# Will this change to a Trainium2 kernel pass its check?

The kernel runs 3 model parts in a row (eva02, sana, gemma270) on the 8 cores of one Trainium2 chip. It is written with Tile and Bass and kept as a source tree under src/, which a build step joins into one file. The check builds it, runs it in the instruction-level simulator with the race detector on, and compares the outputs with a reference. The source before the change passes.

## The change

~~~diff
--- a/src/eva02/attend.py
+++ b/src/eva02/attend.py
@@ -1,5 +1,5 @@
 from concourse import mybir
-from src.eva02 import peaks, qkv, rope
+from src.eva02 import norm_in, peaks, qkv, rope
 OP = mybir.AluOpType
 ACT = mybir.ActivationFunctionType
 SUMS = 7
@@ -57,29 +57,36 @@
     copy = m.nc.scalar.copy if lane is m.act else m.nc.vector.tensor_copy
     L.mixT_at.append(lane.mark(copy(L.mixT[:, tiles[0] * 128 : tiles[-1] * 128 + 128], ps)))
     m.bank_free(L.mixT_at[-1], bank)
-def run(m, L):
-    peaks.whole(m, L, 0, (0, 2))
-    peaks.half(m, L, 1, 0, (4, 5))
-    for tile in range(4):
-        qkv.project_v(m, L, tile)
+def run(m, L, biases):
+    peaks.half(m, L, 0, 0, (0, 1))
+    qkv.project_v(m, L, 0)
+    peaks.half(m, L, 0, 1, (4, 5))
+    peaks.join(m, L, 0)
+    norm_in.weight_parts(m, L, "v", biases, 3)
+    qkv.project_v(m, L, 1)
+    peaks.half(m, L, 1, 0, (0, 1))
+    norm_in.turn_weight_parts(m, L, "v", 6, m.act)
+    qkv.project_v(m, L, 2, 3)
+    peaks.half(m, L, 1, 1, (4, 5))
+    peaks.move(m, L, 0, 6, True, m.act)
+    qkv.correct_v(m, L, 0)
+    scores(m, L, 0)
     qkv.keep_v(m, L, 0, m.act)
+    rope.products(m, L, "q", 0, 1, 256, 512)
     qkv.project(m, L, "q", 4, 5)
-    peaks.half(m, L, 1, 1, (0, 1))
+    peaks.join(m, L, 1)
+    rope.combine(m, L, "q", 0, 4, m.act, 256, 512)
     qkv.project(m, L, "q", 6, 7)
     qkv.correct(m, L, "q", 1)
     rope.products_beside(m, L, "q", 1, 0)
-    peaks.move(m, L, 0, 4, True, m.act)
-    scores(m, L, 0)
-    peaks.join(m, L, 1)
     peaks.half(m, L, 2, 0, (5, 4))
-    for tile in (4, 5):
-        qkv.project_v(m, L, tile)
+    qkv.project_v(m, L, 4, 5)
     scores(m, L, 1)
     values(m, L, 0)
     peaks.move(m, L, 1, SUMS, False, m.act)
     peaks.half(m, L, 2, 1)
-    for tile in (6, 7):
-        qkv.project_v(m, L, tile)
+    qkv.project_v(m, L, 6, 7)
+    qkv.correct_v(m, L, 1)
     qkv.keep_v(m, L, 1, m.dve)
     scores(m, L, 2)
     values(m, L, 1)
--- a/src/eva02/layer.py
+++ b/src/eva02/layer.py
@@ -18,59 +18,60 @@
         setattr(L, name, {})
     L.bank_turn = -1
     L.p_at, L.p_free = [None] * 3, [None] * 3
-def projections(m, L, cols, strided):
+def projections(m, L, biases, strided):
     act, dve, pool = m.act, m.dve, m.pool
     warm.keep(m, 7, 6, m.const["hot_at"])
     norm_in.stats(m, L, 0, 1)
-    norm_in.scale(m, L, "k", dve, strided)
+    norm_in.scale(m, L, "k", dve, strided, range(4))
+    norm_in.scale(m, L, "k", pool, strided, range(4, 8))
     for tile, count in enumerate((8, 1, 2)):
         norm_in.turn(m, L, tile, act)
+        if tile == 1:
+            biases.turn(6)
         warm.keep(m, 7, count)
     norm_in.stats(m, L, 2, 3)
+    norm_in.turn(m, L, 3, act)
     qkv.project(m, L, "k", 0, 1)
     norm_in.scale(m, L, "q", pool, strided)
-    norm_in.turn(m, L, 3, act)
+    norm_in.turn(m, L, 4, act)
     qkv.project(m, L, "k", 2)
     norm_in.join(m, L, 0)
     norm_in.stats(m, L, 4)
-    norm_in.turn(m, L, 4, act)
+    norm_in.turn(m, L, 5, act)
     qkv.project(m, L, "k", 3)
     norm_in.token_parts(m, L, 0)
-    rope.over_std(m, L, 0, dve)
-    norm_in.stats(m, L, 5, 6, 7)
-    norm_in.turn_token_parts(m, L, 0, 6, act)
-    norm_in.turn(m, L, 5, act)
+    rope.over_std(m, L, 0, pool)
+    norm_in.turn(m, L, 6, act)
+    qkv.project(m, L, "k", 4)
+    norm_in.turn(m, L, 7, act)
+    norm_in.stats(m, L, 5)
+    norm_in.turn_token_parts(m, L, 0, 7, act)
+    qkv.project(m, L, "k", 5)
+    norm_in.weight_sums(m, L, "qk", strided, 6)
+    norm_in.weight_parts(m, L, "qk", biases, 6)
+    qkv.project(m, L, "k", 6)
+    norm_in.turn_weight_parts(m, L, "qk", 2, act)
+    norm_in.stats(m, L, 6, 7)
+    norm_in.scale(m, L, "v", pool, strided)
     rope.tables(m, L, 0, (6, 7), (act, act))
-    qkv.project(m, L, "k", 4)
-    norm_in.turn(m, L, 6, act)
-    qkv.project(m, L, "k", 5)
-    norm_in.turn(m, L, 7, act)
+    qkv.correct(m, L, "k", 0)
+    qkv.project(m, L, "q", 0, 1, 2, 3)
+    qkv.correct(m, L, "q", 0)
+    qkv.project(m, L, "k", 7)
     norm_in.join(m, L, 1)
-    norm_in.scale(m, L, "v", pool, strided)
-    norm_in.weight_sums(m, L, "qk", strided, 7)
-    cols.turn(6)
-    qkv.project(m, L, "k", 6)
+    rope.products(m, L, "q", 0, 1, 0, 256)
     norm_in.token_parts(m, L, 1)
     rope.over_std(m, L, 1, dve)
-    qkv.project(m, L, "k", 7)
     norm_in.turn_token_parts(m, L, 1, 6, act)
-    norm_in.weight_parts(m, L, "qk", cols, 7)
-    qkv.project(m, L, "q", 0, 1)
-    norm_in.turn_weight_parts(m, L, "qk", 1, act)
-    qkv.correct(m, L, "k", 0)
+    qkv.correct(m, L, "k", 1)
+    rope.combine(m, L, "q", 0, 7, act, 0, 256)
+    rope.tables(m, L, 1, (0, 1), (act, act))
     rope.products(m, L, "k", 0, 0)
-    rope.tables(m, L, 1, (2, 0), (act, act))
-    qkv.project(m, L, "q", 2, 3)
-    qkv.correct(m, L, "q", 0)
-    qkv.correct(m, L, "k", 1)
-    rope.products(m, L, "q", 0, 1)
-    norm_in.weight_sums(m, L, "v", strided, 7)
     rope.combine(m, L, "k", 0, 3, act)
-    rope.products(m, L, "k", 1, 2)
-    norm_in.weight_parts(m, L, "v", cols, 7)
-    rope.combine(m, L, "q", 0, 5, act)
-    rope.combine(m, L, "k", 1, 4, act)
-    norm_in.turn_weight_parts(m, L, "v", 7, act)
+    for a, bank in ((0, 6), (256, 4)):
+        rope.products(m, L, "k", 1, 2, a, a + 256)
+        rope.combine(m, L, "k", 1, bank, act, a, a + 256)
+    norm_in.weight_sums(m, L, "v", strided, 3)
     m.preload("Exp")
 def rest(m, L, cols, rows, with_piece, beside_norm, at_end):
     clear_old(m, L)
--- a/src/eva02/peaks.py
+++ b/src/eva02/peaks.py
@@ -15,15 +15,6 @@
         q, k = (L.arm[n][rows(h), :] for n in "qk")
         inst = m.nc.tensor.matmul(m.psum.bank(bank), q[:, tile * 128 : (tile + 1) * 128], k[:, half * 512 : half * 512 + 512], start=True, stop=True)
     L.scored[tile, half] = m.pe.mark(inst)
-def whole(m, L, tile, pairs):
-    for half in range(2):
-        score(m, L, tile, half, [pair + half for pair in pairs])
-    m.dve.wait(L.filled)
-    for h, pair in enumerate(pairs):
-        m.dve.wait(L.scored[tile, 1])
-        src = m.psum.banks(pair, 2).rearrange("p a b -> p (a b)")
-        L.rounded[tile] = m.dve.mark(m.nc.vector.tensor_reduce(L.spread[:, tile, 64 * h : 64 * h + 1], src, X, OP.max))
-        m.bank_free(L.rounded[tile], pair, pair + 1)
 def half(m, L, tile, half, banks=None):
     banks = banks or [next_bank(L), next_bank(L)]
     score(m, L, tile, half, banks)
--- a/src/eva02/qkv.py
+++ b/src/eva02/qkv.py
@@ -2,7 +2,7 @@
 from src.eva02 import norm_in
 OP = mybir.AluOpType
 ACT = mybir.ActivationFunctionType
-BANKS = {("k", 0): 3, ("k", 1): 4, ("q", 0): 5, ("q", 1): 6}
+BANKS = {("k", 0): 3, ("k", 1): 4, ("q", 0): 5, ("q", 1): 2}
 def project(m, L, n, *tiles):
     for tile in tiles:
         g, i = divmod(tile, 4)
@@ -16,15 +16,21 @@
     m.pe.wait(L.ax_at[g], L.aw_at[n])
     at, i = slice(g * 512, (g + 1) * 512), norm_in.NAMES.index(n)
     L.raw_at[n, g] = m.pe.mark(m.nc.tensor.matmul(m.psum.bank(BANKS[n, g]), L.aw[:, i, :], L.ax[:, at], start=False, stop=True, skip_group_check=True))
-def project_v(m, L, tile):
-    bank, at = 7 - tile // 4, slice(tile * 128, (tile + 1) * 128)
-    if tile % 4 == 0:
-        m.bank_wait(bank)
-    m.pe.wait(L.xT_at[tile], L.wg_at["v"], L.ax_at[tile // 4], L.aw_at["v"])
-    out = m.psum.bank(bank)[:, (tile % 4) * 128 : (tile % 4 + 1) * 128]
-    for k in range(8):
-        m.nc.tensor.matmul(out, L.xT[:, k, at], L.wg["v"][:, k, :], start=k == 0, stop=False)
-    L.v_done = m.pe.mark(m.nc.tensor.matmul(out, L.ax[:, at], L.aw[:, 2, :], start=False, stop=True))
+def project_v(m, L, *tiles):
+    for tile in tiles:
+        bank, at = 7 - tile // 4, slice(tile * 128, (tile + 1) * 128)
+        if tile % 4 == 0:
+            m.bank_wait(bank)
+        m.pe.wait(L.xT_at[tile], L.wg_at["v"])
+        out = m.psum.bank(bank)[:, (tile % 4) * 128 : (tile % 4 + 1) * 128]
+        for k in range(8):
+            m.nc.tensor.matmul(out, L.xT[:, k, at], L.wg["v"][:, k, :], start=tile % 4 + k == 0, stop=False, skip_group_check=True)
+def correct_v(m, L, g):
+    m.pe.wait(L.ax_at[g], L.aw_at["v"])
+    for tile in range(4 * g, 4 * g + 4):
+        out = m.psum.bank(7 - g)[:, (tile % 4) * 128 : (tile % 4 + 1) * 128]
+        inst = m.nc.tensor.matmul(out, L.ax[:, tile * 128 : (tile + 1) * 128], L.aw[:, 2, :], start=False, stop=True, skip_group_check=True)
+    L.v_done = m.pe.mark(inst)
 def keep_v(m, L, g, lane):
     lane.wait(L.v_done, L.va_ones, L.rstd_at[g])
     bank, tiles = 7 - g, range(4 * g, 4 * g + 4)
--- a/src/eva02/rope.py
+++ b/src/eva02/rope.py
@@ -21,13 +21,14 @@
         lane.wait(m.pe.mark(inst))
         L.tables_at[g].append(lane.mark(copy(L.trigT[:, i, g * 512 : (g + 1) * 512], m.psum.bank(bank))))
         m.bank_free(L.tables_at[g][-1], bank)
-def products(m, L, n, g, slot):
+def products(m, L, n, g, slot, a=0, b=512):
     v, dve = m.nc.vector, m.dve
-    dve.wait(L.raw_at[n, g], L.tables_at[g], L.turn_free.get(slot))
-    x = m.psum.bank(BANKS[n, g]).unsqueeze(1).to_broadcast([128, 2, 512])
-    done = dve.mark(v.tensor_tensor(L.t[:, slot, :, :], x, L.trigT[:, :, g * 512 : (g + 1) * 512], OP.mult))
+    dve.wait(L.raw_at[n, g], L.tables_at[g], L.turn_free.get(slot) if a == 0 else None)
+    x = m.psum.bank(BANKS[n, g])[:, a:b].unsqueeze(1).to_broadcast([128, 2, b - a])
+    done = dve.mark(v.tensor_tensor(L.t[:, slot, :, a:b], x, L.trigT[:, :, g * 512 + a : g * 512 + b], OP.mult))
     L.products_at[n, g] = (slot, done)
-    m.bank_free(done, BANKS[n, g])
+    if b == 512:
+        m.bank_free(done, BANKS[n, g])
 def products_beside(m, L, n, g, slot):
     at, g_ = slice(g * 512, (g + 1) * 512), m.nc.gpsimd
     m.act.wait(L.raw_at[n, g])
@@ -38,15 +39,15 @@
     for i in range(2):
         done = m.pool.mark(g_.tensor_tensor(L.t[:, slot, i, :], x, L.trigT[:, i, at], OP.mult))
     L.products_at[n, g] = (slot, done)
-def combine(m, L, n, g, bank, lane):
-    at, t = slice(g * 512, (g + 1) * 512), m.nc.tensor
+def combine(m, L, n, g, bank, lane, a=0, b=512):
+    t, out = m.nc.tensor, m.psum.bank(bank)[:, 0 : b - a]
     slot, done = L.products_at[n, g]
     m.pe.wait(done, m.const["eye_at"])
     m.bank_wait(bank)
-    t.matmul(m.psum.bank(bank), m.const["eye"], L.t[:, slot, 0, :], start=True, stop=False)
-    summed = L.turn_free[slot] = m.pe.mark(t.matmul(m.psum.bank(bank), m.const["swap"], L.t[:, slot, 1, :], start=False, stop=True))
+    t.matmul(out, m.const["eye"], L.t[:, slot, 0, a:b], start=True, stop=False)
+    summed = L.turn_free[slot] = m.pe.mark(t.matmul(out, m.const["swap"], L.t[:, slot, 1, a:b], start=False, stop=True))
     lane.wait(summed)
     copy = m.nc.scalar.copy if lane is m.act else m.nc.vector.tensor_copy
-    L.arm_at[n, g] = lane.mark(copy(L.arm[n][:, at], m.psum.bank(bank)))
+    L.arm_at[n, g] = lane.mark(copy(L.arm[n][:, g * 512 + a : g * 512 + b], out))
     m.bank_free(L.arm_at[n, g], bank)
 
--- a/src/schedule.py
+++ b/src/schedule.py
@@ -10,7 +10,8 @@
 from src.gemma270.plan import Plan as GemmaPlan, cols as gemma_cols, load_cache, loads as gemma_loads
 from src.sana import layer as sana, norm_in, qkv as sana_qkv
 from src.sana.plan import Plan as SanaPlan, loads as sana_loads
-EVA_COLS = [("eva02_g_m", 8), ("eva02_b_m", 8), ("eva02_g_hid", 11), ("eva02_b_hid", 11), ("eva02_b_q", 1), ("eva02_b_k", 1), ("eva02_b_v", 1)]
+EVA_COLS = [("eva02_g_m", 8), ("eva02_b_m", 8), ("eva02_g_hid", 11), ("eva02_b_hid", 11)]
+BIASES = [("eva02_b_q", 1), ("eva02_b_k", 1), ("eva02_b_v", 1)]
 SANA_COLS = [("sana_g_a", 9), ("sana_b_a", 9), ("sana_g_m", 9), ("sana_b_m", 9), ("sana_b_q", 9), ("sana_b_mup", 12)]
 ROWS = [("eva02_b_gate", 0, 0), ("sana_b_o", 0, 1344), ("eva02_b_up", 32, 0), ("sana_b_mdown", 32, 1344)]
 ROWS += [("sana_b_k", 64, 0), ("sana_b_v", 64, 1152), ("eva02_b_o", 96, 0), ("eva02_b_down", 96, 1024)]
@@ -32,6 +33,7 @@
     G = GemmaPlan(m, S.y)
     shelf = Shelf(m.sbuf, "c", "const")
     consts.place(m, shelf)
+    biases = consts.Columns(m, shelf, "b", BIASES)
     cols = consts.Columns(m, shelf, "e", EVA_COLS)
     scols = consts.Columns(m, shelf, "s", SANA_COLS)
     gcols = consts.Columns(m, shelf, "g", gemma_cols())
@@ -43,6 +45,8 @@
     with m.section("eva02_sana"):
         consts.load(m, m.act)
         tokens.load_all(m, E, lambda: strided.load(m.sp))
+        biases.clear()
+        biases.load(m.act)
         consts.build(m)
         for x in (cols, scols, gcols):
             x.clear()
@@ -50,9 +54,9 @@
         eva02.begin(m, E)
         eva02.fill(m, E)
         rows.clear()
-        eva02.projections(m, E, cols, strided)
+        eva02.projections(m, E, biases, strided)
         hello = m.exchange.hello(E.arm_at["k", 1])
-        attend.run(m, E)
+        attend.run(m, E, biases)
         m.preload("Sqrt")
         small = [lambda: rows.load(m.sp, ROWS), lambda: scols.load(m.sp), lambda: gcols.load(m.sp), lambda: tokens.load_own(m, E)]
         for load, upto in zip(small, ("e_gate0", "e_up0", "e_gate1", "e_up1")):
@@ -63,6 +67,7 @@
         load_cache(m, G, "v", [], [0])
         m.sp.wait(hello)
         project.trade(m, E, rows, lambda: turn_keys((0, 1), (3, 6), m.dve, m.act)())
+        cols.turn(7)
         scols.turn(4)
         gcols.turn(5)
         m.sp.wait(m.exchange.sent["mix"])
~~~

## Review

The diff splits combine for q and k into column ranges, and each call overwrites L.arm_at[n, g]. The scoring code in src/eva02/peaks.py, whose function whole is removed, reads L.arm. Which waits does score take before it reads L.arm, and how do half, join and move use banks and L.spread?

~~~text
$ cat -n src/eva02/peaks.py | sed -n '1,75p'
1	from concourse import mybir
2	OP = mybir.AluOpType
3	X = mybir.AxisListType.X
4	BANKS = (4, 5, 6)
5	def rows(h):
6	    return slice(64 * h, 64 * h + 64)
7	def next_bank(L):
8	    L.bank_turn = getattr(L, "bank_turn", -1) + 1
9	    return BANKS[L.bank_turn % len(BANKS)]
10	def score(m, L, tile, half, banks):
11	    m.pe.wait(L.arm_at["q", tile // 4], L.arm_at["k", half])
12	    for bank in banks:
13	        m.bank_wait(bank)
14	    for h, bank in enumerate(banks):
15	        q, k = (L.arm[n][rows(h), :] for n in "qk")
16	        inst = m.nc.tensor.matmul(m.psum.bank(bank), q[:, tile * 128 : (tile + 1) * 128], k[:, half * 512 : half * 512 + 512], start=True, stop=True)
17	    L.scored[tile, half] = m.pe.mark(inst)
18	def whole(m, L, tile, pairs):
19	    for half in range(2):
20	        score(m, L, tile, half, [pair + half for pair in pairs])
21	    m.dve.wait(L.filled)
22	    for h, pair in enumerate(pairs):
23	        m.dve.wait(L.scored[tile, 1])
24	        src = m.psum.banks(pair, 2).rearrange("p a b -> p (a b)")
25	        L.rounded[tile] = m.dve.mark(m.nc.vector.tensor_reduce(L.spread[:, tile, 64 * h : 64 * h + 1], src, X, OP.max))
26	        m.bank_free(L.rounded[tile], pair, pair + 1)
27	def half(m, L, tile, half, banks=None):
28	    banks = banks or [next_bank(L), next_bank(L)]
29	    score(m, L, tile, half, banks)
30	    for h, bank in enumerate(banks):
31	        m.dve.wait(L.scored[tile, half])
32	        L.peak_at[tile, half] = m.dve.mark(m.nc.vector.tensor_reduce(L.peak[:, tile, h, half : half + 1], m.psum.bank(bank), X, OP.max))
33	        m.bank_free(L.peak_at[tile, half], bank)
34	def join(m, L, tile):
35	    m.dve.wait(L.peak_at[tile, 1], L.filled)
36	    first, second = L.peak[:, tile, :, 0], L.peak[:, tile, :, 1]
37	    L.rounded[tile] = m.dve.mark(m.nc.vector.tensor_tensor(L.spread[:, tile, 0:128:64], first, second, OP.max))
38	def move(m, L, tile, bank, fresh, lane):
39	    m.pe.wait(L.rounded[tile], L.filled)
40	    if fresh:
41	        m.bank_wait(bank)
42	    out = m.psum.bank(bank)[:, 384:512]
43	    lane.wait(m.pe.mark(m.nc.tensor.matmul(out, L.spread[:, tile, :], m.const["eye"], start=fresh, stop=True, skip_group_check=True)))
44	    copy = m.nc.scalar.copy if lane is m.act else m.nc.vector.tensor_copy
45	    L.row_at[tile] = lane.mark(copy(L.peaks[:, tile * 128 : (tile + 1) * 128], out))
46	    if fresh:
47	        m.bank_free(L.row_at[tile], bank)
~~~

score waits for L.arm_at of q and k, then bank_wait per bank, and half(0, 1) would take banks 4 and 5; move copies from one bank. Hazards from the diff: bank 5 keeps q columns 256 to 512 unfreed, bank 2 is new for q, v groups share a start flag, and aw_at waits move. How do project, correct and keep_v claim and read their banks?

~~~text
$ cat -n src/eva02/qkv.py | sed -n '1,50p'
1	from concourse import mybir
2	from src.eva02 import norm_in
3	OP = mybir.AluOpType
4	ACT = mybir.ActivationFunctionType
5	BANKS = {("k", 0): 3, ("k", 1): 4, ("q", 0): 5, ("q", 1): 6}
6	def project(m, L, n, *tiles):
7	    for tile in tiles:
8	        g, i = divmod(tile, 4)
9	        if i == 0:
10	            m.bank_wait(BANKS[n, g])
11	        m.pe.wait(L.xT_at[tile], L.wg_at[n])
12	        out = m.psum.bank(BANKS[n, g])[:, i * 128 : (i + 1) * 128]
13	        for k in range(8):
14	            m.nc.tensor.matmul(out, L.wg[n][:, k, :], L.xT[:, k, tile * 128 : (tile + 1) * 128], start=i + k == 0, stop=False, skip_group_check=True)
15	def correct(m, L, n, g):
16	    m.pe.wait(L.ax_at[g], L.aw_at[n])
17	    at, i = slice(g * 512, (g + 1) * 512), norm_in.NAMES.index(n)
18	    L.raw_at[n, g] = m.pe.mark(m.nc.tensor.matmul(m.psum.bank(BANKS[n, g]), L.aw[:, i, :], L.ax[:, at], start=False, stop=True, skip_group_check=True))
19	def project_v(m, L, tile):
20	    bank, at = 7 - tile // 4, slice(tile * 128, (tile + 1) * 128)
21	    if tile % 4 == 0:
22	        m.bank_wait(bank)
23	    m.pe.wait(L.xT_at[tile], L.wg_at["v"], L.ax_at[tile // 4], L.aw_at["v"])
24	    out = m.psum.bank(bank)[:, (tile % 4) * 128 : (tile % 4 + 1) * 128]
25	    for k in range(8):
26	        m.nc.tensor.matmul(out, L.xT[:, k, at], L.wg["v"][:, k, :], start=k == 0, stop=False)
27	    L.v_done = m.pe.mark(m.nc.tensor.matmul(out, L.ax[:, at], L.aw[:, 2, :], start=False, stop=True))
28	def keep_v(m, L, g, lane):
29	    lane.wait(L.v_done, L.va_ones, L.rstd_at[g])
30	    bank, tiles = 7 - g, range(4 * g, 4 * g + 4)
31	    src = m.psum.bank(bank).rearrange("p (t h e) -> p t h e", t=4, h=2)
32	    if lane is m.act:
33	        for tile in tiles:
34	            out = L.va[:, tile, :, 0:64]
35	            L.va_at[g] = m.act.mark(m.nc.scalar.activation(out, src[:, tile % 4, :, :], ACT.Identity, bias=m.const["zero"][:, 0:1], scale=L.rstd[:, tile : tile + 1]))
36	    else:
37	        over = L.rstd[:, tiles[0] : tiles[-1] + 1].unsqueeze(2).to_broadcast([128, 4, 64])
38	        for h in range(2):
39	            L.va_at[g] = lane.mark(lane.e.tensor_tensor(L.va[:, tiles[0] : tiles[-1] + 1, h, 0:64], src[:, :, h, :], over, OP.mult))
40	    m.bank_free(L.va_at[g], bank)
~~~

The diff of products frees BANKS[n, g] where b is 512, and score in src/eva02/peaks.py line 13 takes bank_wait for each bank. The second call of products for q sits behind half(0, 1) and half(1, 1) in the new run. Where are bank_wait and bank_free defined, and where does src/ call them?

~~~text
$ grep -rnE 'bank_wait|bank_free' src
src/sana/mix.py:18:        m.bank_wait(j)
src/sana/mix.py:36:        m.bank_free(mark if b == C.KT else None, 0, 1, 2, 3)
src/sana/project.py:34:        m.bank_free(L.x1_at[-1][1], bank)
src/sana/ffn.py:28:            m.bank_free(L.hidT_at[g][k], bank)
src/sana/qkv.py:23:        m.bank_free(mark, c)
src/sana/qkv.py:34:        m.bank_free(L.v_at[c], 3 + c)
src/sana/qkv.py:42:        m.bank_wait(bank)
src/sana/qkv.py:51:        m.bank_free(L.part_at, bank)
src/sana/qkv.py:62:        m.bank_free(mark, c)
src/common/turn.py:7:    m.bank_wait(bank)
src/common/turn.py:23:    m.bank_free(marks[-1], bank)
src/common/turn.py:29:    m.bank_free(mark, bank)
src/common/warm.py:3:    m.bank_wait(bank)
src/common/warm.py:6:    m.bank_free(m.pe.mark(inst), bank)
src/common/machine.py:73:    def bank_wait(self, bank):
src/common/machine.py:75:    def bank_free(self, mark, *banks):
src/common/consts.py:85:        m.bank_wait(bank)
src/common/consts.py:90:        m.bank_free(self.ready, bank)
src/common/dense.py:5:        m.bank_wait(bank)
src/common/dense.py:14:    m.bank_wait(bank)
src/common/dense.py:20:    m.bank_wait(bank)
src/common/pair.py:11:        m.bank_free(done, bank)
src/common/pair.py:24:    m.bank_free(done, bank)
src/gemma270/project.py:9:    m.bank_wait(2)
src/gemma270/project.py:20:    m.bank_free(gained, 2)
src/gemma270/rms.py:7:    m.bank_wait(bank)
src/gemma270/rms.py:11:    m.bank_free(ready, bank)
src/gemma270/rms.py:16:    m.bank_wait(bank)
src/gemma270/rms.py:21:    m.bank_free(ready, bank)
src/gemma270/ffn.py:21:        m.bank_wait(bank)
src/gemma270/ffn.py:29:    m.bank_free(done, 0)
src/gemma270/ffn.py:32:    m.bank_free(L.hid_at, 6)
src/gemma270/ffn.py:37:    m.bank_wait(7)
src/gemma270/ffn.py:44:    m.bank_free(done, 7)
src/gemma270/ffn.py:48:    m.bank_wait(3)
src/gemma270/ffn.py:55:    m.bank_wait(4)
src/gemma270/ffn.py:59:    m.bank_free(L.xrow_at, 4)
src/gemma270/ffn.py:69:    m.bank_free(gained, 3)
src/gemma270/ffn.py:72:    m.bank_wait(6)
src/gemma270/ffn.py:77:    m.bank_free(L.rows_at, 6)
(90 lines in all)
~~~

The qkv lines show that project calls bank_wait at a group's first tile, and keep_v frees bank 7 or 6 at line 40; the grep put the definitions at src/common/machine.py lines 73 and 75. Does bank_wait refuse or block a bank whose last user has not freed it, or does it wait on the latest recorded mark alone?

~~~text
$ cat -n src/common/machine.py | sed -n '20,99p'
20	        for m in marks:
21	            if isinstance(m, list):
22	                self.wait(*m)
23	            elif m is not None and m[2] in (None, self.section):
24	                sem, value, section = m
25	                key = (id(sem), section)
26	                if self.seen.get(key, 0) < value:
27	                    self.e.wait_ge(sem, value)
28	                    self.seen[key] = value
29	class Batch:
30	    def __init__(self, tc, name):
31	        self.sem = tc.alloc_semaphore(name)
32	        self.n = 0
33	    def add(self, lane, out, in_):
34	        lane.e.dma_start(out=out, in_=in_).then_inc(self.sem, 16)
35	        self.n += 16
36	    @property
37	    def all(self):
38	        return (self.sem, self.n, None)
39	class Machine:
40	    def __init__(self, tc, ins):
41	        nc = tc.nc
42	        self.tc, self.nc, self.ins = tc, nc, ins
43	        self.pe = Lane(tc, nc.tensor, "pe")
44	        self.act = Lane(tc, nc.scalar, "act")
45	        self.dve = Lane(tc, nc.vector, "dve")
46	        self.pool = Lane(tc, nc.gpsimd, "pool")
47	        self.sp = Lane(tc, nc.sync, "sp")
48	        self.lanes = (self.pe, self.act, self.dve, self.pool, self.sp)
49	        self.sbuf = arena.Sbuf(nc)
50	        self.psum = arena.Psum(nc)
51	        self.const = {}
52	        self.stream = None
53	        self.exchange = None
54	    @contextmanager
55	    def section(self, name):
56	        done = {}
57	        for lane in self.lanes:
58	            lane.enter(name)
59	        self.psum.free = [None] * 8
60	        before = {i.name for i in self.nc.all_instructions()}
61	        with self.tc.tile_critical(name=name, done=done):
62	            self.also, self.named = {}, []
63	            yield self
64	            body = [i for i in self.nc.all_instructions() if i.name not in before]
65	            mine = [*self.sbuf.touched(body), self.psum.t[:], *self.named]
66	            for lane in self.lanes[:4]:
67	                if lane.n:
68	                    done[(lane.sem, lane.n)] = mine
69	            for (sem, value, _), tensors in self.also.items():
70	                done[(sem, value)] = tensors
71	    def preload(self, function):
72	        self.nc.scalar.preload_act_table(getattr(mybir.ActivationFunctionType, function))
73	    def bank_wait(self, bank):
74	        self.pe.wait(self.psum.free[bank])
75	    def bank_free(self, mark, *banks):
76	        for b in banks:
77	            self.psum.free[b] = mark
~~~

bank_wait at lines 73-74 waits on the latest mark in psum.free alone, so an unfreed bank 5 does not block half(0, 1). Inside the body of the tile_critical section at line 61, the kernel's own waits order work across engines. In src/eva02/attend.py, which banks do scores and values take, and could they meet q's second group in bank 2 or v in banks 7 and 6?

~~~text
$ cat -n src/eva02/attend.py | sed -n '1,80p'
1	from concourse import mybir
2	from src.eva02 import peaks, qkv, rope
3	OP = mybir.AluOpType
4	ACT = mybir.ActivationFunctionType
5	SUMS = 7
6	TILES = 8
7	def scores(m, L, step):
8	    tile, part = divmod(step, 2)
9	    pair = 2 * ((step + 1) % 2)
10	    at = slice(tile * 128, (tile + 1) * 128)
11	    for h in range(2):
12	        m.bank_wait(pair + h)
13	    for j in range(4):
14	        key = (4 * part + j) * 128
15	        for h in range(2):
16	            out = m.psum.bank(pair + h)[:, j * 128 : (j + 1) * 128]
17	            q, k = (L.arm[n][peaks.rows(h), :] for n in "qk")
18	            m.nc.tensor.matmul(out, k[:, key : key + 128], q[:, at], start=j == 0, stop=False, skip_group_check=True)
19	    m.pe.wait(L.row_at[tile])
20	    for h in range(2):
21	        row = L.peaks[peaks.rows(h), at].unsqueeze(1).to_broadcast([64, 4, 128])
22	        inst = m.nc.tensor.matmul(m.psum.bank(pair + h), L.minus[peaks.rows(h), :], row, start=False, stop=True, skip_group_check=True)
23	    m.act.wait(m.pe.mark(inst), L.p_free[step % 3])
24	    src = m.psum.banks(pair, 2).rearrange("p a b -> p (a b)")
25	    mark = m.act.mark(m.nc.scalar.activation(L.p[:, step % 3, :], src, ACT.Exp, bias=m.const["zero"][:, 0:1], scale=0.125))
26	    m.bank_free(mark, pair, pair + 1)
27	    L.p_at[step % 3] = mark
28	def values(m, L, step):
29	    tile, part = divmod(step, 2)
30	    m.pe.wait(L.p_at[step % 3], L.va_at[part], L.row_at.get(tile + 1) if part else None)
31	    if part == 0:
32	        m.bank_wait(SUMS)
33	    for j in range(4):
34	        for h in range(2):
35	            out = m.psum.bank(SUMS)[:, h * 65 : h * 65 + 65]
36	            at = h * 512 + j * 128
37	            inst = m.nc.tensor.matmul(
38	                out, L.p[:, step % 3, at : at + 128], L.va[:, 4 * part + j, h, 0:65], start=part + j + h == 0, stop=part == 1 and j == 3, skip_group_check=True
39	            )
40	    L.p_free[step % 3] = m.pe.mark(inst)
41	def divide(m, L, tile):
42	    v, dve = m.nc.vector, m.dve
43	    dve.wait(L.p_free[(2 * tile + 1) % 3])
44	    src = m.psum.bank(SUMS, 130).rearrange("p (h e) -> p h e", e=65)
45	    over = L.over[:, tile, :]
46	    dve.wait(dve.mark(v.reciprocal(over, src[:, :, 64])))
47	    out = L.mix[:, tile, :].rearrange("p (h e) -> p h e", h=2)
48	    L.mix_at[tile] = dve.mark(v.tensor_tensor(out, src[:, :, 0:64], over.unsqueeze(2).to_broadcast([128, 2, 64]), OP.mult))
49	    m.bank_free(L.mix_at[tile], SUMS)
50	def turn_mix(m, L, tiles, bank, lane):
51	    m.pe.wait(*(L.mix_at[tile] for tile in tiles))
52	    m.bank_wait(bank)
53	    ps = m.psum.half_words(bank, 128 * len(tiles))
54	    for i, tile in enumerate(tiles):
55	        inst = m.nc.tensor.transpose(ps[:, i * 128 : (i + 1) * 128], L.mix[:, tile, :], m.const["eye"])
56	    lane.wait(m.pe.mark(inst))
57	    copy = m.nc.scalar.copy if lane is m.act else m.nc.vector.tensor_copy
58	    L.mixT_at.append(lane.mark(copy(L.mixT[:, tiles[0] * 128 : tiles[-1] * 128 + 128], ps)))
59	    m.bank_free(L.mixT_at[-1], bank)
60	def run(m, L):
61	    peaks.whole(m, L, 0, (0, 2))
62	    peaks.half(m, L, 1, 0, (4, 5))
63	    for tile in range(4):
64	        qkv.project_v(m, L, tile)
65	    qkv.keep_v(m, L, 0, m.act)
66	    qkv.project(m, L, "q", 4, 5)
67	    peaks.half(m, L, 1, 1, (0, 1))
68	    qkv.project(m, L, "q", 6, 7)
69	    qkv.correct(m, L, "q", 1)
70	    rope.products_beside(m, L, "q", 1, 0)
71	    peaks.move(m, L, 0, 4, True, m.act)
72	    scores(m, L, 0)
73	    peaks.join(m, L, 1)
74	    peaks.half(m, L, 2, 0, (5, 4))
75	    for tile in (4, 5):
76	        qkv.project_v(m, L, tile)
77	    scores(m, L, 1)
78	    values(m, L, 0)
79	    peaks.move(m, L, 1, SUMS, False, m.act)
80	    peaks.half(m, L, 2, 1)
~~~

Line 9 of src/eva02/attend.py gives step 0 the pair 2 and 3 and step 1 the pair 0 and 1, so bank 5 is not theirs. The diff now splits norm_in.scale for k between dve and pool, and norm_in is not changed. Does scale take a range, and who sets or waits on wg_at, ax_at and aw_at?

~~~text
$ grep -rnE 'wg_at|ax_at|aw_at|def scale|def weight_|def turn|def join|def token_parts|rstd_at' src/eva02
src/eva02/norm_in.py:13:def join(m, L, g):
src/eva02/norm_in.py:20:def token_parts(m, L, g):
src/eva02/norm_in.py:27:    L.rstd_at[g] = dve.mark(v.reciprocal(L.rstd[:, at], std))
src/eva02/norm_in.py:35:def turn_token_parts(m, L, g, bank, lane):
src/eva02/norm_in.py:42:    L.ax_at[g] = lane.mark(copy(m, lane)(L.ax[:, g * 512 : (g + 1) * 512], out))
src/eva02/norm_in.py:43:    m.bank_free(L.ax_at[g], bank)
src/eva02/norm_in.py:44:def scale(m, L, n, lane, strided, ks=range(C.KT)):
src/eva02/norm_in.py:48:    L.wg_at.setdefault(n, []).append(lane.mark(inst))
src/eva02/norm_in.py:49:def weight_sums(m, L, names, strided, bank):
src/eva02/norm_in.py:50:    m.pe.wait(*(L.wg_at[n] for n in names), m.const["ones_at"])
src/eva02/norm_in.py:59:def weight_parts(m, L, names, cols, bank):
src/eva02/norm_in.py:75:def turn_weight_parts(m, L, names, bank, lane):
src/eva02/norm_in.py:85:    L.aw_at |= {name: mark for name in names}
src/eva02/norm_in.py:86:def turn(m, L, t, lane):
src/eva02/layer.py:15:    for name in ("joined_at", "std_at", "rstd_at", "cx_at", "ax_at", "wg_at", "aw_at", "xT_at", "wide_at", "tables_at"):
src/eva02/layer.py:17:    for name in ("raw_at", "products_at", "turn_free", "arm_at", "va_at", "scored", "rounded", "row_at", "peak_at", "mix_at"):
src/eva02/project.py:28:def turn_own(m, L, cols):
src/eva02/rope.py:6:    lane.wait(L.trig_at, L.rstd_at[g])
src/eva02/rope.py:26:    dve.wait(L.raw_at[n, g], L.tables_at[g], L.turn_free.get(slot))
src/eva02/rope.py:33:    m.act.wait(L.raw_at[n, g])
src/eva02/peaks.py:34:def join(m, L, tile):
src/eva02/attend.py:50:def turn_mix(m, L, tiles, bank, lane):
src/eva02/hidden.py:5:def join(m, L, g):
src/eva02/hidden.py:16:def turned(m, L, g, cols, banks, lanes):
src/eva02/qkv.py:11:        m.pe.wait(L.xT_at[tile], L.wg_at[n])
src/eva02/qkv.py:16:    m.pe.wait(L.ax_at[g], L.aw_at[n])
src/eva02/qkv.py:18:    L.raw_at[n, g] = m.pe.mark(m.nc.tensor.matmul(m.psum.bank(BANKS[n, g]), L.aw[:, i, :], L.ax[:, at], start=False, stop=True, skip_group_check=True))
src/eva02/qkv.py:23:    m.pe.wait(L.xT_at[tile], L.wg_at["v"], L.ax_at[tile // 4], L.aw_at["v"])
src/eva02/qkv.py:29:    lane.wait(L.v_done, L.va_ones, L.rstd_at[g])
~~~

scale takes ks, and src/eva02/norm_in.py line 48 appends each mark to wg_at, so line 11 of qkv.py waits for dve and pool both. The same file sets ax_at and aw_at at lines 42 and 85. Which banks, tiles and waits do weight_sums, weight_parts and turn_weight_parts use, now that qk and v are built with banks 6, 2 and 3?

~~~text
$ cat -n src/eva02/norm_in.py | sed -n '1,80p'
1	from concourse import mybir
2	from src.eva02 import config as C
3	OP = mybir.AluOpType
4	ACT = mybir.ActivationFunctionType
5	TURN_BANKS = (0, 1, 2)
6	NAMES = "qkv"
7	def stats(m, L, *tiles):
8	    v, dve = m.nc.vector, m.dve
9	    for t in tiles:
10	        dve.wait(L.x_at[t])
11	        for h in range(2):
12	            L.stats_at = dve.mark(v.bn_stats(L.xstats[:, t, h, :], L.x[:, t, h * 512 : (h + 1) * 512]))
13	def join(m, L, g):
14	    m.dve.wait(L.stats_at)
15	    at = slice(g * 4, g * 4 + 4)
16	    for t in range(g * 4, g * 4 + 4):
17	        L.joined_at[g] = m.dve.mark(m.nc.vector.bn_aggr(L.mv[:, t, :], L.xstats[:, t, :, :].rearrange("p a b -> p (a b)")))
18	    m.act.wait(L.joined_at[g], m.const["ones_at"])
19	    L.std_at[g] = m.act.mark(m.nc.scalar.activation(L.std[:, at], L.mv[:, at, 1], ACT.Sqrt, bias=m.const["eps"], scale=1.0))
20	def token_parts(m, L, g):
21	    v, dve = m.nc.vector, m.dve
22	    at = slice(g * 4, g * 4 + 4)
23	    cx, mean, std = L.cx[:, at, :], L.mv[:, at, 0], L.std[:, at]
24	    dve.wait(L.filled, L.joined_at[g])
25	    a = dve.mark(v.tensor_scalar(cx[:, :, 0:4:2], L.mv[:, at, 0:1].to_broadcast([128, 4, 2]), -1.0, None, OP.mult))
26	    dve.wait(L.std_at[g])
27	    L.rstd_at[g] = dve.mark(v.reciprocal(L.rstd[:, at], std))
28	    b = dve.mark(v.tensor_copy(cx[:, :, 3:7:2], std.unsqueeze(2).to_broadcast([128, 4, 2])))
29	    dve.wait(a)
30	    dve.mark(v.scalar_tensor_tensor(cx[:, :, 1], mean, -1.0, cx[:, :, 0], OP.mult, OP.subtract))
31	    dve.wait(b)
32	    L.cx_at[g] = dve.mark(v.tensor_tensor(cx[:, :, 4], std, cx[:, :, 3], OP.subtract))
33	def copy(m, lane):
34	    return m.nc.scalar.copy if lane is m.act else m.nc.vector.tensor_copy
35	def turn_token_parts(m, L, g, bank, lane):
36	    m.pe.wait(L.cx_at[g], m.const["eye_at"])
37	    m.bank_wait(bank)
38	    out = m.psum.half_words(bank, 512)
39	    for t in range(4):
40	        inst = m.nc.tensor.transpose(out[:, t * 128 : (t + 1) * 128], L.cx[:, g * 4 + t, :], m.const["eye"])
41	    lane.wait(m.pe.mark(inst))
42	    L.ax_at[g] = lane.mark(copy(m, lane)(L.ax[:, g * 512 : (g + 1) * 512], out))
43	    m.bank_free(L.ax_at[g], bank)
44	def scale(m, L, n, lane, strided, ks=range(C.KT)):
45	    lane.wait(L.w_at[n], strided.loaded)
46	    for k in ks:
47	        inst = lane.e.tensor_scalar(L.wg[n][:, k, :], L.w[n][:, k, :], strided.gain(k), None, OP.mult)
48	    L.wg_at.setdefault(n, []).append(lane.mark(inst))
49	def weight_sums(m, L, names, strided, bank):
50	    m.pe.wait(*(L.wg_at[n] for n in names), m.const["ones_at"])
51	    m.bank_wait(bank)
52	    for n in names:
53	        at = 2 * NAMES.index(n)
54	        for j in range(2):
55	            for k in range(C.KT):
56	                lhs, rhs = (L.wg[n], m.const["ones"][:, 0:1]) if j == 0 else (L.w[n], strided.shift(k))
57	                inst = m.nc.tensor.matmul(m.psum.bank(bank)[:, at + j : at + j + 1], lhs[:, k, :], rhs, start=k == 0, stop=k == C.KT - 1)
58	    L.sums_at = m.pe.mark(inst)
59	def weight_parts(m, L, names, cols, bank):
60	    v, dve = m.nc.vector, m.dve
61	    i0, n = NAMES.index(names[0]), len(names)
62	    ps = m.psum.bank(bank, 6).rearrange("p (i j) -> p i j", j=2)[:, i0 : i0 + n, :]
63	    cw, b = L.cw[:, i0 : i0 + n, :], L.bias[:, i0 : i0 + n]
64	    given = cols.at[f"eva02_b_{names[0]}"][0]
65	    dve.wait(L.sums_at, L.filled, cols.ready)
66	    one = dve.mark(v.tensor_copy(cw[:, :, 0:2], ps[:, :, 0:1].to_broadcast([128, n, 2])))
67	    two = dve.mark(v.tensor_tensor(b, ps[:, :, 1], cols.t[:, given : given + n], OP.add))
68	    dve.wait(one)
69	    freed = dve.mark(v.tensor_tensor(cw[:, :, 2], ps[:, :, 0], cw[:, :, 0], OP.subtract))
70	    m.bank_free(freed, bank)
71	    dve.wait(two)
72	    three = dve.mark(v.tensor_copy(cw[:, :, 3:5], b.unsqueeze(2).to_broadcast([128, n, 2])))
73	    dve.wait(three)
74	    L.cw_at = dve.mark(v.tensor_tensor(cw[:, :, 5], b, cw[:, :, 3], OP.subtract))
75	def turn_weight_parts(m, L, names, bank, lane):
76	    i0, n = NAMES.index(names[0]), len(names)
77	    m.pe.wait(L.cw_at, m.const["eye_at"])
78	    m.bank_wait(bank)
79	    out = m.psum.half_words(bank, 128 * n)
80	    for i in range(n):
~~~

The norm_in lines show that weight_parts waits for sums_at and cols.ready and calls no bank_wait, while turn_weight_parts waits for cw_at and then calls bank_wait. Still open from the diff: over_std of group 0 moves to pool, products and combine work on halves of L.t, and products reads BANKS[n, g] late. In src/eva02/rope.py, what do these wait for and which bank do they read?

~~~text
$ cat -n src/eva02/rope.py | sed -n '1,55p'
1	from concourse import mybir
2	from src.eva02.qkv import BANKS
3	OP = mybir.AluOpType
4	def over_std(m, L, g, lane):
5	    at = slice(g * 4, g * 4 + 4)
6	    lane.wait(L.trig_at, L.rstd_at[g])
7	    over = L.rstd[:, at].unsqueeze(2).unsqueeze(3).to_broadcast([128, 4, 32, 2])
8	    for i in range(2):
9	        dst = L.wide[:, at, i, :].rearrange("p t (d r) -> p t d r", r=2)
10	        L.wide_at[g] = lane.mark(lane.e.tensor_tensor(dst, L.trig[:, i, at, :].unsqueeze(3).to_broadcast([128, 4, 32, 2]), over, OP.mult))
11	def tables(m, L, g, banks, lanes):
12	    m.pe.wait(L.wide_at[g], m.const["eye_at"])
13	    L.tables_at[g] = []
14	    for i, (bank, lane) in enumerate(zip(banks, lanes)):
15	        copy = m.nc.scalar.copy if lane is m.act else m.nc.vector.tensor_copy
16	        m.bank_wait(bank)
17	        for t in range(4):
18	            for h in range(2):
19	                out = m.psum.bank(bank)[64 * h : 64 * h + 64, t * 128 : (t + 1) * 128]
20	                inst = m.nc.tensor.matmul(out, L.wide[:, 4 * g + t, i, :], m.const["eye"], start=True, stop=True)
21	        lane.wait(m.pe.mark(inst))
22	        L.tables_at[g].append(lane.mark(copy(L.trigT[:, i, g * 512 : (g + 1) * 512], m.psum.bank(bank))))
23	        m.bank_free(L.tables_at[g][-1], bank)
24	def products(m, L, n, g, slot):
25	    v, dve = m.nc.vector, m.dve
26	    dve.wait(L.raw_at[n, g], L.tables_at[g], L.turn_free.get(slot))
27	    x = m.psum.bank(BANKS[n, g]).unsqueeze(1).to_broadcast([128, 2, 512])
28	    done = dve.mark(v.tensor_tensor(L.t[:, slot, :, :], x, L.trigT[:, :, g * 512 : (g + 1) * 512], OP.mult))
29	    L.products_at[n, g] = (slot, done)
30	    m.bank_free(done, BANKS[n, g])
31	def products_beside(m, L, n, g, slot):
32	    at, g_ = slice(g * 512, (g + 1) * 512), m.nc.gpsimd
33	    m.act.wait(L.raw_at[n, g])
34	    x = L.x[:, 0, 0:512]
35	    copied = m.act.mark(m.nc.scalar.copy(x, m.psum.bank(BANKS[n, g])))
36	    m.bank_free(copied, BANKS[n, g])
37	    m.pool.wait(copied, L.tables_at[g], L.turn_free.get(slot))
38	    for i in range(2):
39	        done = m.pool.mark(g_.tensor_tensor(L.t[:, slot, i, :], x, L.trigT[:, i, at], OP.mult))
40	    L.products_at[n, g] = (slot, done)
41	def combine(m, L, n, g, bank, lane):
42	    at, t = slice(g * 512, (g + 1) * 512), m.nc.tensor
43	    slot, done = L.products_at[n, g]
44	    m.pe.wait(done, m.const["eye_at"])
45	    m.bank_wait(bank)
46	    t.matmul(m.psum.bank(bank), m.const["eye"], L.t[:, slot, 0, :], start=True, stop=False)
47	    summed = L.turn_free[slot] = m.pe.mark(t.matmul(m.psum.bank(bank), m.const["swap"], L.t[:, slot, 1, :], start=False, stop=True))
48	    lane.wait(summed)
49	    copy = m.nc.scalar.copy if lane is m.act else m.nc.vector.tensor_copy
50	    L.arm_at[n, g] = lane.mark(copy(L.arm[n][:, at], m.psum.bank(bank)))
51	    m.bank_free(L.arm_at[n, g], bank)
~~~

Line 27 of src/eva02/rope.py reads the whole raw bank of BANKS[n, g], bank 5 for q group 0, and the halves of L.t wait on products_at and tables_at. An open point is the new Columns object biases, with clear, load and turn. In src/common/consts.py, what memory, semaphore and bank does a Columns object claim, and what orders its clear and load?

~~~text
$ cat -n src/common/consts.py | sed -n '32,111p'
32	    hot = c["hot"]
33	    m.dve.wait(m.dve.mark(nc.vector.memset(hot, 0.0)))
34	    for i in range(4):
35	        c["hot_at"] = m.dve.mark(nc.vector.memset(hot[32 * i : 32 * i + 1, i, :], 1.0))
36	    m.act.wait(c["eye32_at"])
37	    c["eye_at"] = m.act.mark(nc.scalar.copy(c["pair"], c["raw"]))
38	class Rows:
39	    def __init__(self, m, shelf, width):
40	        self.m = m
41	        self.t = shelf.put("rows", [128, width], BF16)
42	        self.at = {}
43	    def clear(self):
44	        self.zeroed = self.m.pool.mark(self.m.nc.gpsimd.memset(self.t, 0.0))
45	    def load(self, lane, names):
46	        batch = Batch(self.m.tc, "rows")
47	        lane.wait(self.zeroed)
48	        for name, part, col in names:
49	            source = self.m.ins[name]
50	            n = source.shape[0]
51	            batch.add(lane, self.t[part : part + 1, col : col + n], source[:].unsqueeze(0))
52	            self.at[name] = (part, col)
53	        self.loaded = batch.all
54	    def row(self, name, a, b):
55	        part, col = self.at[name]
56	        self.m.pe.wait(self.loaded, self.m.const["hot_at"])
57	        return self.m.const["hot"][:, part // 32, :], self.t[:, col + a : col + b]
58	class Columns:
59	    def __init__(self, m, shelf, group, names):
60	        self.m, self.at, self.group = m, {}, group
61	        total = 0
62	        for name, n in names:
63	            self.at[name] = (total, n)
64	            total += n
65	        self.total = total
66	        self.raw = shelf.put(f"stage_{group}", [128, 128], BF16)
67	        self.t = shelf.put(f"cols_{group}", [128, total], FP32)
68	    def clear(self):
69	        self.zeroed = self.m.pool.mark(self.m.nc.gpsimd.memset(self.raw, 0.0))
70	    def load(self, lane):
71	        batch = Batch(self.m.tc, f"cols_{self.group}")
72	        lane.wait(self.zeroed)
73	        for name, (at, n) in self.at.items():
74	            source = self.m.ins[name]
75	            if len(source.shape) == 2:
76	                source = source[0, :]
77	            whole = source.shape[0] // 128
78	            batch.add(lane, self.raw[at : at + whole, :], source[0 : whole * 128].rearrange("(n p) -> n p", p=128))
79	            if whole < n:
80	                batch.add(lane, self.raw[at + whole : at + n, :], source[-128 + source.shape[0] :].unsqueeze(0))
81	        self.loaded = batch.all
82	    def turn(self, bank):
83	        m = self.m
84	        m.pe.wait(self.loaded, m.const["eye_at"])
85	        m.bank_wait(bank)
86	        out = m.psum.half_words(bank, self.total)
87	        done = m.pe.mark(m.nc.tensor.transpose(out, self.raw[0 : self.total, :], m.const["eye"][0 : self.total, 0 : self.total]))
88	        m.act.wait(done)
89	        self.ready = m.act.mark(m.nc.scalar.copy(self.t, out))
90	        m.bank_free(self.ready, bank)
91	    def col(self, name, i):
92	        at, n = self.at[name]
93	        assert i < n
94	        return self.t[:, at + i : at + i + 1]
95	class Strided:
96	    def __init__(self, m, shelf, gain, shift):
97	        self.m, self.names = m, (gain, shift)
98	        self.raw = shelf.put("strided_raw", [128, 2, 8], BF16)
99	    def load(self, lane):
100	        batch = Batch(self.m.tc, "strided")
101	        for i, name in enumerate(self.names):
102	            batch.add(lane, self.raw[:, i, :], self.m.ins[name].rearrange("(p k) -> p k", k=8))
103	        self.loaded = batch.all
104	    def gain(self, k):
105	        return self.raw[:, 0, k : k + 1]
106	    def shift(self, k):
107	        return self.raw[:, 1, k : k + 1]
~~~

Lines 58-90 show a cleared 128-column bf16 stage, its own load semaphore, a wait for it in turn, and half_words(bank, total), where total becomes 3 for biases. The shelf named in the diff for Columns must hold one more stage. How large is that shelf, and how does half_words deal with 3 words?

~~~text
$ grep -rnE 'class (Shelf|Psum|Sbuf)|def (put|half_words|bank|banks|touched)\b|Shelf\(|\"const\"|assert|REGIONS|half_words\(|self\.free|ap\(|bitcast|[0-9]+ \* 1024' src/common
src/common/turn.py:8:    out = m.psum.half_words(bank)
src/common/turn.py:17:        src = m.psum.half_words(bank)[rows[0] if rows else slice(0, 128), at : at + dst.shape[1]]
src/common/arena.py:6:REGIONS = {
src/common/arena.py:7:    "const": 10624,
src/common/arena.py:12:REGIONS["work"] = END - BASE - sum(REGIONS.values())
src/common/arena.py:15:    for key, size in REGIONS.items():
src/common/arena.py:20:class Sbuf:
src/common/arena.py:25:        assert nc.sbuf_base == END, nc.sbuf_base
src/common/arena.py:30:        assert offset % 32 == 0 and offset + n <= REGIONS[region], f"{name}: {offset}+{n} > {REGIONS[region]}"
src/common/arena.py:34:    def touched(self, instructions):
src/common/arena.py:38:class Shelf:
src/common/arena.py:41:    def put(self, name, shape, dtype):
src/common/arena.py:48:class Psum:
src/common/arena.py:51:        self.free = [None] * 8
src/common/arena.py:52:    def bank(self, b, cols=512):
src/common/arena.py:54:    def banks(self, b, n):
src/common/arena.py:56:    def half_words(self, b, cols=1024):
src/common/arena.py:57:        return self.t[:, b, :].bitcast(BF16)[:, 0:cols]
src/common/stream.py:9:        self.ready = self.freed = self.slot = None
src/common/consts.py:86:        out = m.psum.half_words(bank, self.total)
src/common/consts.py:93:        assert i < n
src/common/exchange.py:11:    assert kept.bit_count() == ENGINES
src/common/exchange.py:44:            assert peer.peer_dma_mask.bit_count() == self.PAIR_ENGINES
src/common/exchange.py:65:        s.clobber_nop([s.lower_ap(whole)])
src/common/exchange.py:70:        s.keepalive_nop([s.lower_ap(whole)])
~~~

The grep shows a const region of 10624 bytes, asserted at src/common/arena.py line 30, and half_words at line 57 slices any count, so 3 words are taken as they are. What else is put on the const shelf, with which shapes, and do 256 more stage bytes plus one more column tile still fit?

~~~text
$ grep -rnE 'shelf\.put\(|Shelf\(|Rows\(|Strided\(|Columns\(|offset \+= |def put|self\.at = |[Ss]helf\.at|\.put\(name|_COLS = |place\(self|return \[?\(?\"?gemma|def cols|\+ 31|// 32|"const"' src
src/sana/plan.py:9:        w = Shelf(m.sbuf, "s", "work")
src/sana/plan.py:20:        w2 = Shelf(m.sbuf, "s", "work", mark)
src/sana/plan.py:25:        w3 = Shelf(m.sbuf, "s", "work", mark)
src/schedule.py:13:EVA_COLS = [("eva02_g_m", 8), ("eva02_b_m", 8), ("eva02_g_hid", 11), ("eva02_b_hid", 11), ("eva02_b_q", 1), ("eva02_b_k", 1), ("eva02_b_v", 1)]
src/schedule.py:14:SANA_COLS = [("sana_g_a", 9), ("sana_b_a", 9), ("sana_g_m", 9), ("sana_b_m", 9), ("sana_b_q", 9), ("sana_b_mup", 12)]
src/schedule.py:33:    shelf = Shelf(m.sbuf, "c", "const")
src/schedule.py:35:    cols = consts.Columns(m, shelf, "e", EVA_COLS)
src/schedule.py:36:    scols = consts.Columns(m, shelf, "s", SANA_COLS)
src/schedule.py:37:    gcols = consts.Columns(m, shelf, "g", gemma_cols())
src/schedule.py:38:    rows = consts.Rows(m, shelf, 2496)
src/schedule.py:39:    strided = consts.Strided(m, shelf, "eva02_g_a", "eva02_b_a")
src/common/norm.py:13:        self.stats = shelf.put(f"{name}_stats", [128, pieces, 6], FP32)
src/common/norm.py:14:        self.mv = shelf.put(f"{name}_mv", [128, 2], FP32)
src/common/norm.py:15:        self.rstd = shelf.put(f"{name}_rstd", [128, 1], FP32)
src/common/arena.py:7:    "const": 10624,
src/common/arena.py:26:    def place(self, name, shape, dtype, region, offset):
src/common/arena.py:40:        self.sbuf, self.prefix, self.region, self.at = sbuf, prefix, region, offset
src/common/arena.py:41:    def put(self, name, shape, dtype):
src/common/arena.py:46:        self.at += -(-n // 32) * 32
src/common/consts.py:14:    c["raw"] = shelf.put("raw", [128, 256], FP32)
src/common/consts.py:16:    c["pair"] = shelf.put("pair", [128, 256], BF16)
src/common/consts.py:19:        c[name] = shelf.put(name, [128, n], dtype)
src/common/consts.py:20:    c["hot"] = shelf.put("hot", [128, 4, 128], BF16)
src/common/consts.py:41:        self.t = shelf.put("rows", [128, width], BF16)
src/common/consts.py:42:        self.at = {}
src/common/consts.py:57:        return self.m.const["hot"][:, part // 32, :], self.t[:, col + a : col + b]
src/common/consts.py:66:        self.raw = shelf.put(f"stage_{group}", [128, 128], BF16)
src/common/consts.py:67:        self.t = shelf.put(f"cols_{group}", [128, total], FP32)
src/common/consts.py:98:        self.raw = shelf.put("strided_raw", [128, 2, 8], BF16)
src/common/exchange.py:17:        self.at = 0
src/common/exchange.py:24:        self.at += -(-n // 32) * 32
src/gemma270/plan.py:12:        w = Shelf(s, "g", "work", 33792)
src/gemma270/plan.py:13:        def put(**sizes):
src/gemma270/plan.py:15:                setattr(self, name, w.put(name, [128, *shape], dtype))
src/gemma270/plan.py:27:def cols():
src/eva02/plan.py:9:        w = Shelf(s, "e", "work")
src/eva02/plan.py:38:        f = Shelf(s, "f", "work")
~~~

Known items on the const shelf are raw 1024 bytes, pair 512, hot 1024, rows 4992, four stages 1024, strided 32 and the column tiles; the tiles put at src/common/consts.py line 19 are not yet sized. Which sizes does the loop at line 19 add?

~~~text
$ cat -n src/common/consts.py | sed -n '1,37p'
1	import numpy as np
2	from concourse import mybir
3	from src.common.arena import BF16, FP32, Shelf
4	from src.common.machine import Batch
5	OP = mybir.AluOpType
6	def swap_matrix():
7	    p = np.zeros((128, 128), np.float32)
8	    for i in range(0, 128, 2):
9	        p[i + 1, i] = -1.0
10	        p[i, i + 1] = 1.0
11	    return p
12	def place(m, shelf):
13	    c = m.const
14	    c["raw"] = shelf.put("raw", [128, 256], FP32)
15	    c["eye32"] = c["raw"][:, 0:128]
16	    c["pair"] = shelf.put("pair", [128, 256], BF16)
17	    c["eye"], c["swap"] = c["pair"][:, 0:128], c["pair"][:, 128:256]
18	    for name, n, dtype in (("ones", 128, BF16), ("zero", 8, FP32), ("eps", 1, FP32), ("eps_sana", 1, FP32)):
19	        c[name] = shelf.put(name, [128, n], dtype)
20	    c["hot"] = shelf.put("hot", [128, 4, 128], BF16)
21	    c["spare_row"] = c["hot"].rearrange("p a b -> p (a b)")
22	def load(m, lane):
23	    table = m.nc.inline_tensor(np.concatenate([np.eye(128, dtype=np.float32), swap_matrix()], axis=1), name="eye_swap")
24	    batch = Batch(m.tc, "eye_load")
25	    batch.add(lane, m.const["raw"], table[:, :])
26	    m.preload("Sqrt")
27	    m.const["eye32_at"] = batch.all
28	def build(m):
29	    nc, c = m.nc, m.const
30	    for name, value in (("ones", 1.0), ("zero", 0.0), ("eps", 1e-6), ("eps_sana", 1e-5)):
31	        c["ones_at"] = m.pool.mark(nc.gpsimd.memset(c[name], value))
32	    hot = c["hot"]
33	    m.dve.wait(m.dve.mark(nc.vector.memset(hot, 0.0)))
34	    for i in range(4):
35	        c["hot_at"] = m.dve.mark(nc.vector.memset(hot[32 * i : 32 * i + 1, i, :], 1.0))
36	    m.act.wait(c["eye32_at"])
37	    c["eye_at"] = m.act.mark(nc.scalar.copy(c["pair"], c["raw"]))
~~~

The loop at line 18 adds 256 + 32 + 32 + 32 = 352 bytes, so with at most 512 bytes for the gcols tile the const shelf needs 9920 of 10624, and biases fits. No lines read give bank 5 a guard. Does the run on the changed kernel show outputs that differ from the reference?

## Verdict

1. The change multiplies q group 0 in two halves. BANKS puts its raw sums in bank 5. Columns 0 to 256 are read in projections, columns 256 to 512 in attend.run, and bank 5 is freed only with the second half.
2. Before, one products call (rope.py 24-30) read all 512 columns and freed bank 5 before any score could take it.
3. Now half(0, 1, (4, 5)) and half(1, 1, (4, 5)) precede the second products call. score (peaks.py 10-17) calls bank_wait(5), but machine.py 73-77 waits on the last recorded mark alone, and the first products call records none. The matmul with start=True overwrites bank 5, including the unread q columns.
4. The order is fixed: score waits for arm_at of q, which follows the first products; the DVE reduce waits for scored, and the second products follows on the DVE; half(2, 0) then waits for its mark. No race follows. The second half multiplies scores of tile 1, so q tiles 2 and 3 are wrong.
5. Closed: wg_at holds a list per name (norm_in.py 48); scores(0) frees banks 2 and 3 (attend.py 26) before q group 1 claims bank 2; weight_parts waits for sums_at and cols.ready (line 65); biases has its own semaphore and waits (consts.py 68-90); the const shelf needs at most 9920 of 10624 bytes.
6. Open, of less weight: the waits in attend.run after line 80, and other users of the L.t memory. Step 3 weighs most: likely a clean run with wrong values.

Forecast: wrong values.

## The check

~~~text
tile_stack_eva02_sana_gemma270.py: 43 modules, 2059 lines
Relative error of output 0 in the simulator: 7.457e-01
Relative error of output 1 in the simulator: 4.906e-01
Relative error of output 2 in the simulator: 4.933e-01
E   AssertionError: relative error 7.456915e-01 > 2e-2 in output 0
E   assert 0.7456914921170178 < 0.02
1 failed
~~~

## Finding the cause

The run ended with wrong values, error 7.457e-01 in output 0, and no race message, as the overwritten q columns in bank 5 would give. A cure is another bank for the second halves of tiles 0 and 1; bank 2 was last taken by turn_weight_parts for qk. Do these lines free it?

~~~text
$ cat -n src/eva02/norm_in.py | sed -n '75,110p'
75	def turn_weight_parts(m, L, names, bank, lane):
76	    i0, n = NAMES.index(names[0]), len(names)
77	    m.pe.wait(L.cw_at, m.const["eye_at"])
78	    m.bank_wait(bank)
79	    out = m.psum.half_words(bank, 128 * n)
80	    for i in range(n):
81	        inst = m.nc.tensor.transpose(out[:, i * 128 : (i + 1) * 128], L.cw[:, i0 + i, :], m.const["eye"])
82	    lane.wait(m.pe.mark(inst))
83	    mark = lane.mark(copy(m, lane)(L.aw[:, i0 : i0 + n, :].rearrange("p i n -> p (i n)"), out))
84	    m.bank_free(mark, bank)
85	    L.aw_at |= {name: mark for name in names}
86	def turn(m, L, t, lane):
87	    bank = TURN_BANKS[t % 3]
88	    m.pe.wait(L.x_at[t], m.const["eye_at"])
89	    m.bank_wait(bank)
90	    out = m.psum.half_words(bank)
91	    for k in range(C.KT):
92	        inst = m.nc.tensor.transpose(out[:, k * 128 : (k + 1) * 128], L.x[:, t, k : C.D : 8], m.const["eye"])
93	    lane.wait(m.pe.mark(inst))
94	    dst = L.xT[:, :, t * 128 : (t + 1) * 128]
95	    L.xT_at[t] = lane.mark(copy(m, lane)(dst, out.rearrange("p (k t) -> p k t", k=C.KT)))
96	    m.bank_free(L.xT_at[t], bank)
~~~

The second products call for q sits in attend.run behind two score calls that name bank 5. The order of the changed file decides whether bank 2 is idle there and when scores next claims it. Which lines of the changed src/eva02/attend.py claim banks 2, 4 and 5, and what follows to the end of run?

~~~text
$ cat -n src/eva02/attend.py | sed -n '60,119p'
60	def run(m, L, biases):
61	    peaks.half(m, L, 0, 0, (0, 1))
62	    qkv.project_v(m, L, 0)
63	    peaks.half(m, L, 0, 1, (4, 5))
64	    peaks.join(m, L, 0)
65	    norm_in.weight_parts(m, L, "v", biases, 3)
66	    qkv.project_v(m, L, 1)
67	    peaks.half(m, L, 1, 0, (0, 1))
68	    norm_in.turn_weight_parts(m, L, "v", 6, m.act)
69	    qkv.project_v(m, L, 2, 3)
70	    peaks.half(m, L, 1, 1, (4, 5))
71	    peaks.move(m, L, 0, 6, True, m.act)
72	    qkv.correct_v(m, L, 0)
73	    scores(m, L, 0)
74	    qkv.keep_v(m, L, 0, m.act)
75	    rope.products(m, L, "q", 0, 1, 256, 512)
76	    qkv.project(m, L, "q", 4, 5)
77	    peaks.join(m, L, 1)
78	    rope.combine(m, L, "q", 0, 4, m.act, 256, 512)
79	    qkv.project(m, L, "q", 6, 7)
80	    qkv.correct(m, L, "q", 1)
81	    rope.products_beside(m, L, "q", 1, 0)
82	    peaks.half(m, L, 2, 0, (5, 4))
83	    qkv.project_v(m, L, 4, 5)
84	    scores(m, L, 1)
85	    values(m, L, 0)
86	    peaks.move(m, L, 1, SUMS, False, m.act)
87	    peaks.half(m, L, 2, 1)
88	    qkv.project_v(m, L, 6, 7)
89	    qkv.correct_v(m, L, 1)
90	    qkv.keep_v(m, L, 1, m.dve)
91	    scores(m, L, 2)
92	    values(m, L, 1)
93	    divide(m, L, 0)
94	    L.early_free = [L.v_done, L.products_at["q", 1][1]]
95	    m.stream.done("e_qkv", L.v_done)
96	    L.mixT_at = []
97	    for tile in range(1, TILES):
98	        s = 2 * tile
99	        if tile + 1 < TILES:
100	            peaks.join(m, L, tile + 1)
101	        if tile + 2 < TILES:
102	            peaks.half(m, L, tile + 2, 0)
103	        scores(m, L, s + 1)
104	        if tile == 1:
105	            rope.combine(m, L, "q", 1, peaks.next_bank(L), m.act)
106	        values(m, L, s)
107	        if tile + 1 < TILES:
108	            peaks.move(m, L, tile + 1, SUMS, False, m.act if tile < 6 else m.dve)
109	        if tile + 2 < TILES:
110	            peaks.half(m, L, tile + 2, 1)
111	        if tile + 1 < TILES:
112	            scores(m, L, s + 2)
113	        if tile == 6:
114	            turn_mix(m, L, (0, 1, 2, 3, 4, 5), 4, m.dve)
115	        values(m, L, s + 1)
116	        divide(m, L, tile)
117	    turn_mix(m, L, (6, 7), 5, m.dve)
~~~

Line 84 of src/eva02/norm_in.py frees bank 2 after its copy, and lines 63 and 70 of src/eva02/attend.py put scores in bank 5 before line 75 reads q there. Bank 2 is next claimed by scores at line 73. Do the outputs agree once lines 63 and 70 use banks 4 and 2?

The message names no race and no bad read; it gives relative error 7.457e-01 in output 0. BANKS in src/eva02/qkv.py holds q group 0 in bank 5. The changed products frees that bank only after columns 256 to 512, at line 75 of src/eva02/attend.py. Lines 63 and 70 there, half(0, 1) and half(1, 1) with banks (4, 5), come first. bank_wait waits only on the latest recorded mark, so it does not see that half of bank 5 is still unread. The score matmul starts afresh and overwrites it. Every access is ordered, so the DVE multiplies scores of tile 1 by trigT, and combine writes them to L.arm for q tiles 2 and 3. The pair (4, 5) in the new run set it off.

~~~diff
--- a/src/eva02/attend.py
+++ b/src/eva02/attend.py
@@ -60,14 +60,14 @@
 def run(m, L, biases):
     peaks.half(m, L, 0, 0, (0, 1))
     qkv.project_v(m, L, 0)
-    peaks.half(m, L, 0, 1, (4, 5))
+    peaks.half(m, L, 0, 1, (4, 2))
     peaks.join(m, L, 0)
     norm_in.weight_parts(m, L, "v", biases, 3)
     qkv.project_v(m, L, 1)
     peaks.half(m, L, 1, 0, (0, 1))
     norm_in.turn_weight_parts(m, L, "v", 6, m.act)
     qkv.project_v(m, L, 2, 3)
-    peaks.half(m, L, 1, 1, (4, 5))
+    peaks.half(m, L, 1, 1, (4, 2))
     peaks.move(m, L, 0, 6, True, m.act)
     qkv.correct_v(m, L, 0)
     scores(m, L, 0)
~~~

The check likely passes. Bank 2 is freed by turn_weight_parts for qk, each half frees it after its DVE reduction, and scores(0) waits for that mark. Bank 5 then keeps q columns 256 to 512 until line 75 reads them, so q tiles 2 and 3 are right.

~~~text
tile_stack_eva02_sana_gemma270.py: 43 modules, 2059 lines
Relative error of output 0 in the simulator: 4.547e-03
Relative error of output 1 in the simulator: 4.138e-03
Relative error of output 2 in the simulator: 5.546e-03
1 passed
~~~

The fix was run again with one part left out at a time (lines of the changed kernel):
- src/eva02/attend.py:63: needed; without it: E   AssertionError: relative error 7.465109e-01 > 2e-2 in output 0
- src/eva02/attend.py:70: needed; without it: E   AssertionError: relative error 7.456915e-01 > 2e-2 in output 0

## Why

In src/eva02/qkv.py, BANKS places the raw sums of q group 0 in PSUM bank 5. The change reads columns 0 to 256 in projections and columns 256 to 512 only at line 75 of src/eva02/attend.py. Lines 63 and 70 put scores in bank 5 before that. bank_wait in src/common/machine.py waits on the last mark in psum.free alone, and products puts none there until b is 512, so neither score waited for the second read. The changed kernel ended with relative error 7.457e-01 in output 0. With bank 2 in both lines the check passed; restoring bank 5 in either line alone failed again.

In these runs the outputs agreed where the last products read of q group 0 preceded the next score in its bank, and failed where a score came first.

Read before the verdict: src/eva02/peaks.py:1-75, src/eva02/qkv.py:1-50, src/common/machine.py:20-99, src/eva02/attend.py:1-80, src/eva02/norm_in.py:1-80, src/eva02/rope.py:1-55, src/common/consts.py:32-111, src/common/consts.py:1-37.
